# Will this change to a Trainium2 kernel pass its check?

The kernel runs 3 model parts in a row (sana, mpt1b, qwenmoe) on the 8 cores of one Trainium2 chip. It is written with Tile and Bass and kept as a source tree under src/, which a build step joins into one file. The check builds it, runs it in the instruction-level simulator with the race detector on, and compares the outputs with a reference. The source before the change passes.

## The change

~~~diff
--- a/src/common/gains.py
+++ b/src/common/gains.py
@@ -1,17 +1,21 @@
 from src.common.consts import BF, F32, P
 from src.common.ticks import wait
 class Gains:
-    def __init__(self, e, c, shelf, small, vectors):
-        nc, pe, v = e.nc, e.nc.tensor, e.nc.vector
-        n, long = 16 * len(vectors), [name for name, x in vectors if x.shape[0] > 2048]
+    def __init__(self, e, shelf, name, vectors):
+        self.name, self.vectors = name, vectors
+        n = self.n = 16 * len(vectors)
+        long = self.long = [name for name, x in vectors if x.shape[0] > 2048]
         self.col = {name: 16 * i for i, (name, _) in enumerate(vectors)}
         self.tail = {name: n + 2 * i for i, name in enumerate(long)}
-        rows = shelf.put("gain_rows", [n, P], BF, 0, 0)
-        ends = shelf.put("gain_ends", [1, len(long), 192], BF, 0, 0)
-        small.put("gains", [(rows[self.col[m]:self.col[m] + 16, :], x[0:2048].rearrange("(k p) -> k p", p=P)) for m, x in vectors])
-        small.put("gain_ends", [(ends[:, i, :], dict(vectors)[m][2048:2240].unsqueeze(0)) for i, m in enumerate(long)])
-        self.f, self.b = shelf.put("gains_f", [P, P], F32, 0, 5), shelf.put("gains_b", [P, P], BF, 0, 5)
-        small.wait(pe, "gains", "gain_ends")
+        cols = n + 2 * len(long)
+        self.f, self.b = shelf.put(f"{name}_f", [P, cols], F32, 0, 5), shelf.put(f"{name}_b", [P, cols], BF, 0, 5)
+    def load(self, e, rows, ends):
+        self.rows, self.ends = rows, ends
+        e.stream.put(self.name, [(rows[self.col[m]:self.col[m] + 16, :], x[0:2048].rearrange("(k p) -> k p", p=P)) for m, x in self.vectors]
+                     + [(ends[:, i, :], dict(self.vectors)[m][2048:2240].unsqueeze(0)) for i, m in enumerate(self.long)])
+    def turn(self, e, c):
+        pe, v, n, long, rows, ends = e.nc.tensor, e.nc.vector, self.n, self.long, self.rows, self.ends
+        e.stream.wait(pe, self.name)
         wait(pe, (e.dve, c.made))
         main, rest = e.turns.take(pe), e.side.take(pe)
         pe.transpose(main.bf16[:, 0:n], rows[:], c.ident[0:n, 0:n])
--- a/src/common/outputs.py
+++ b/src/common/outputs.py
@@ -1,19 +1,36 @@
-from src.common.consts import BF, P
+from concourse.replica_groups import get_cc_xor_peer_info
 from src.common.ticks import Tick, wait
-class Output:
-    def __init__(self, e, name, rows, cols):
-        self.e, self.buf = e, e.nc.dram_tensor(f"{name}_all", [rows, cols], BF)
+ENGINES = 4
+def few(mask):
+    bits = [i for i in range(16) if mask >> i & 1][:ENGINES]
+    return sum(1 << i for i in bits)
+class Home:
+    def __init__(self, e, name):
+        self.e = e
         self.sent, self.arrive = Tick(e.tc, f"{name}_sent"), Tick(e.tc, f"{name}_here", fresh=True)
-    def send(self, row, rows, parts, ready):
+    def send(self, dst, src, ready):
         g = self.e.nc.gpsimd
         wait(g, *ready)
-        for src, first, n in parts:
-            dst = self.buf[row:row + rows, first:first + n]
-            op = g.remote_dma_broadcast_einops(dst, src, remote_sem=self.arrive.sem, local_sem=self.sent.sem, repeat="R p n -> S p (R n)")
-            self.arrive.n += op.ins.remote_sem_inc()
-            self.sent.n += g.remote_dma_broadcast_local_sem_inc
+        for arm in g.switch_core_id(n=128):
+            r = arm.logical % 8
+            peer = get_cc_xor_peer_info(arm.logical, r)
+            g.remote_dma(dst[:, r], src, self.arrive.sem, self.sent.sem, peer.peer_pid, peer.peer_routing_id, few(peer.peer_dma_mask))
+            if r:
+                g.sem_inc(self.arrive.sem, 8 * ENGINES)
+        self.sent.n += ENGINES
+        self.arrive.n += 8 * ENGINES
     def finish(self):
         wait(self.e.nc.gpsimd, self.arrive.at(), self.sent.at())
-    def store(self, queue, out):
-        queue.dma_start(out=out[:, :], in_=self.buf[:, :])
+class Spread:
+    def __init__(self, e, name):
+        self.e = e
+        self.sent, self.arrive = Tick(e.tc, f"{name}_sent"), Tick(e.tc, f"{name}_here", fresh=True)
+    def send(self, dst, src, ready):
+        g = self.e.nc.gpsimd
+        wait(g, *ready)
+        op = g.remote_dma_broadcast_einops(dst, src, remote_sem=self.arrive.sem, local_sem=self.sent.sem, repeat="R p n -> S p R n")
+        self.arrive.n += op.ins.remote_sem_inc()
+        self.sent.n += g.remote_dma_broadcast_local_sem_inc
+    def finish(self):
+        wait(self.e.nc.gpsimd, self.arrive.at(), self.sent.at())
 
--- a/src/mpt1b/order.py
+++ b/src/mpt1b/order.py
@@ -1,9 +1,9 @@
-from src.common.consts import P
 from src.mpt1b import attend, columns, mlp, prepare, qkv
 from src.qwenmoe import prepare as qprep
 def attention(k, x):
     e, c, m = k.e, k.c, k.m
-    Gm = prepare.make_G(e, m, k.gains, "mpt1b_g_m", [m.G_read])
+    Gm = prepare.make_G(e, m, k.more, "mpt1b_g_m", [m.G_read])
+    load = lambda *pieces: [prepare.load_down(e, m, k.ins, i, k.free_sana if i == 0 else [e.pe.at()]) for i in pieces]
     QK, T, S, X, here, M, C, x2 = {}, {}, {}, {}, {}, {}, {}, {}
     def scored(t):
         T[t] = qkv.turned(e, c, m, t, QK[t])
@@ -14,6 +14,7 @@
     for t in range(3):
         M[t] = columns.merged(e, c, m, t, x[t])
         QK[t] = qkv.queries_keys(e, c, m, t, x[t], k.gw_qkv, M[t], [lambda: scored(t - 1)] if t else [])
+        load(2 * t, 2 * t + 1)
         qkv.values(e, m, t, M[t], [lambda: mixed(t - 1)] if t else [])
     scored(2)
     gw = prepare.fold(e, m, "up", [Gm])
@@ -25,22 +26,25 @@
     mixed(2)
     residual(1, lambda: send(0))
     residual(2, lambda: send(1))
-    qprep.load_values(e, k.q, k.ins, [e.pe.at()])
-    k.keys = [qprep.turn_keys(e, c, k.q, i) for i in range(8)][6:]
+    load(6, 7)
     send(2)
+    k.y0.finish()
     return x2, gw
 def first_tile(k, x2, gw):
-    e, c, m = k.e, k.c, k.m
-    k.M = [columns.merged(e, c, m, 3 + t, x2[t]) for t in range(3)]
+    e, c, m, q = k.e, k.c, k.m, k.q
+    qprep.load_keys(e, q, k.ins, [])
+    qprep.small_loads(e, q, k.ins, [])
+    qprep.load_values(e, q, k.ins, [])
+    k.M = [columns.merged(e, c, m, 3 + t, x2[t]) for t in range(1)]
     k.H = {0: mlp.hidden(e, c, m, 0, x2[0], gw, k.M[0])}
-    for part in k.y0_parts:
-        k.y0.send(*part)
+    e.nc.scalar.preload_act_table_set(k.ROOTS)
+    k.M += [columns.merged(e, c, m, 3 + t, x2[t]) for t in (1, 2)]
     here = mlp.parts(e, m, 0, mlp.turned(e, c, m, 0, k.H[0]))
     k.H[1] = mlp.hidden(e, c, m, 1, x2[1], gw, k.M[1])
-    k.read = [e.pe.at()]
+    k.keys = [qprep.turn_keys(e, c, q, i) for i in range(8)][6:]
     return last(k, 0, here)
 def last(k, t, here):
     y = mlp.summed(k.e, k.c, k.m, t, here)
-    k.y1.send(P * t, P, [(k.m.y1[:, t, :], 0, 2048)], [y])
+    k.y1.send(k.m.y1_all[t][:], k.m.y1[:, t, :], [y])
     return y
 
--- a/src/mpt1b/plan.py
+++ b/src/mpt1b/plan.py
@@ -6,12 +6,13 @@
         a, self.mine = e.arena, mine
         self.w_qkv = a.place("mw_qkv", "M", 0, [P, KT, 3 * COLS], BF, 0, 3)
         self.w_o = a.place("mw_o", "M", 24576, [P, KT, COLS], BF, 0, 3)
-        self.w_up = a.place("mw_up", "D", 0, [P, KT, HIDDEN], BF, 1, 5)
+        self.w_up = a.place("mw_up", "D", 0, [P, KT, HIDDEN], BF, 1, 4)
         self.w_down = a.place("mw_down", "E", 0, [P, HT, D], BF, 3, 5)
         self.xT = [a.place(f"mxT{t}", "XT", 4608 * (5 + t), [P, KT, P], BF, 3, 3) for t in range(TILES)]
-        self.x2T = [a.place(f"mx2T{t}", "XT", 4608 * (5 + t), [P, KT, P], BF, 4, 4 + t // 2) for t in range(TILES)]
+        self.x2T = [a.place(f"mx2T{t}", "XT", 4608 * (5 + t), [P, KT, P], BF, 4, 4) for t in range(TILES)]
         self.mixT = [a.place(f"mmixT{t}", "XT", 4608 * (1 + t), [P, KT, P], BF, 3, 3) for t in range(TILES)]
-        self.got = [a.place(f"mgot{t}", "XT", 4608 * (1 + t), [P, 8, COLS], BF, 4, 5) for t in range(TILES)]
+        self.got = [a.place(f"mgot{t}", "XT", 4608 * (1 + t), [P, 8, COLS], BF, 4, 5 if t else 4) for t in range(TILES)]
+        self.y1_all = [a.place(f"y1_all{t}", "XT", 4608 * i, [P, 8, COLS], BF, 5, 5) for t, i in enumerate((5, 1, 7))]
         self.part = [a.place(f"mpart{i}", "XT", 4608 * 4 * i, [P, D], BF, 4, 5) for i in range(2)]
         s = Shelf(a, "D", 40960)
         self.qkN = [s.put(f"mqkN{i}", [P, 2 * COLS], BF, 3, 3) for i in range(2)]
--- a/src/mpt1b/prepare.py
+++ b/src/mpt1b/prepare.py
@@ -5,10 +5,10 @@
 from src.mpt1b.config import COLS, HIDDEN, HIDE, KT, ROWS, SCALE, T
 def rows_of(dst, w):
     return (dst, w[:, :].rearrange("(k p) n -> p k n", p=P))
-def small_loads(e, m, I, small):
-    here = bass.ds(e.nc.scalar.snap(e.nc.scalar.partition_id() * COLS), COLS)
-    small.put("m_own", [(m.own[:, i, :], I[f"mpt1b_{g}"][here].unsqueeze(0).to_broadcast((P, COLS))) for i, g in enumerate(("g_a", "g_m"))])
-    small.put("m_slope", [(m.slope_bf[:], I["mpt1b_slope"][:].unsqueeze(0).to_broadcast((P, 2)))])
+def small_loads(e, m, I):
+    here = bass.ds(e.nc.sync.snap(e.cuts.pid * COLS), COLS)
+    e.stream.put("m_own", [(m.own[:, i, :], I[f"mpt1b_{g}"][here].unsqueeze(0).to_broadcast((P, COLS))) for i, g in enumerate(("g_a", "g_m"))]
+                 + [(m.slope_bf[:], I["mpt1b_slope"][:].unsqueeze(0).to_broadcast((P, 2)))])
 def load_attention(e, m, I):
     for i, n in enumerate("qkv"):
         e.stream.put(f"m_{n}", [rows_of(m.w_qkv[:, :, COLS * i:COLS * i + COLS], I[f"mpt1b_w_{n}"])])
@@ -26,14 +26,14 @@
     m.md_free, m.up_loads, m.down_loads = [(e.dve, k)] * 3, [], []
     m.xc_free, m.qkN_free, m.hid_free, m.hidT_free, m.part_free = ([none] * 2 for _ in range(5))
     m.p_free, m.pT_free = [none] * 2, [none] * 2
-def alibi(e, m, small, ready):
+def alibi(e, m, ready):
     g, v = e.nc.gpsimd, e.nc.vector
     wait(g, *ready)
     a = e.pool.mark(g.iota(m.gap[:], pattern=[[1, T]], base=-256, channel_multiplier=-1, allow_small_or_imprecise_dtypes=True))
     b = e.pool.mark(g.memset(m.hide[:], 0.0))
     wait(g, (e.pool, b))
     b = e.pool.mark(g.affine_select(out=m.hide[:], in_=m.hide[:], compare_op=ALU.is_ge, fill=HIDE, base=0, pattern=[[-1, P]], channel_multiplier=1))
-    small.wait(v, "m_slope")
+    e.stream.wait(v, "m_own")
     wait(v, (e.pool, b), *ready)
     k = e.dve.mark(v.tensor_scalar(out=m.slope[:, 2:4], in0=m.slope_bf[:], scalar1=1.0 / SCALE, scalar2=None, op0=ALU.mult))
     wait(v, (e.dve, k))
--- a/src/qwenmoe/order.py
+++ b/src/qwenmoe/order.py
@@ -2,8 +2,8 @@
 from src.qwenmoe import attend, rope, tokens
 def attention(k, x):
     e, c, q = k.e, k.c, k.q
-    ready, root = tokens.scaled(e, c, q, k.gains, x, k.read)
-    z = tokens.projected(e, q, k.small, ready, root)
+    ready, root = tokens.scaled(e, c, q, k.more, x, k.read)
+    z = tokens.projected(e, q, ready, root)
     qT, new = rope.query(e, c, q, rope.rotated(e, q, z))
     wait(e.nc.tensor, k.keys[0])
     sc = attend.scores(e, c, q, k.keys[1], qT)
--- a/src/qwenmoe/plan.py
+++ b/src/qwenmoe/plan.py
@@ -4,8 +4,8 @@
 class Plan:
     def __init__(self, e):
         a = e.arena
-        self.keys = a.place("qkeys", "W", 0, [P, PAIRS, 2, P], BF, 3, 5)
-        self.w_q = a.place("qw_q", "W", 16384, [P, KT, COLS], BF, 3, 5)
+        self.keys = a.place("qkeys", "W", 0, [P, PAIRS, 2, P], BF, 4, 5)
+        self.w_q = a.place("qw_q", "W", 16384, [P, KT, COLS], BF, 4, 5)
         self.vals = a.place("qvals", "M", 0, [P, PAIRS, 2, P], BF, 4, 5)
         self.w_kv = a.place("qw_kv", "M", 16384, [P, KT, 2, COLS], BF, 4, 5)
         self.w_o = a.place("qw_o", "D", 32768, [P, KT, COLS], BF, 1, 5)
@@ -19,7 +19,7 @@
         self.mine = s.put("qmine", [P, 2, B], BF, 4, 5)
         self.xT = s.put("qxT", [P, KT, B], BF, 4, 5)
         self.mixT = s.put("qmixT", [P, KT, B], BF, 4, 5)
-        s = Shelf(a, "XT", 4608 * 5)
+        s = Shelf(a, "D")
         self.xg = s.put("qxg", [P, KT, B], BF, 5, 5)
         self.sq = s.put("qsq", [P, KT, B], BF, 5, 5)
         self.sc = s.put("qsc", [B, 2, S + 1], F32, 5, 5)
@@ -28,11 +28,11 @@
         self.qb = s.put("qqb", [B, 2, P], BF, 5, 5)
         self.qT = s.put("qqT", [P, 2, B], BF, 5, 5)
         self.red = s.put("qred", [B, 16], F32, 5, 5)
-        s = Shelf(a, "XT", 4608 * 6)
         self.p = s.put("qp", [B, 2, S + 1], F32, 5, 5)
         self.pb = s.put("qpb", [B, 2, S + 2], BF, 5, 5)
         self.vn = s.put("qvn", [B, 2, P], BF, 5, 5)
         self.dg = s.put("qdg", [B, 2, B], BF, 5, 5)
         self.y2 = s.put("qy2", [B, COLS], BF, 5, 5)
         self.mix = s.put("qmix", [P, 2, B], BF, 5, 5)
+        self.y2_all = a.place("y2_all", "XT", 4608 * 6, [B, 8, COLS], BF, 5, 5)
 
--- a/src/qwenmoe/prepare.py
+++ b/src/qwenmoe/prepare.py
@@ -5,9 +5,9 @@
     return (dst, w[:, :].rearrange("(k p) n -> p k n", p=P))
 def cache(dst, x):
     return (dst[:].rearrange("p i j e -> p i (j e)"), x[:, :, :, :].rearrange("b h (p j) e -> p (b h) (j e)", j=2))
-def small_loads(e, q, I, small, after):
-    small.put("q_b", [(q.b3[:, COLS * i:COLS * i + COLS], I[f"qwenmoe_b_{n}"][:].unsqueeze(0).to_broadcast((B, COLS))) for i, n in enumerate("qkv")], after)
-    small.put("q_cs", [(q.cs[:, i, :], I[f"qwenmoe_{n}"][:, :].to_broadcast((B, 64))) for i, n in enumerate(("cos", "sin"))])
+def small_loads(e, q, I, after):
+    e.stream.put("q_b", [(q.b3[:, COLS * i:COLS * i + COLS], I[f"qwenmoe_b_{n}"][:].unsqueeze(0).to_broadcast((B, COLS))) for i, n in enumerate("qkv")], after)
+    e.stream.put("q_cs", [(q.cs[:, i, :], I[f"qwenmoe_{n}"][:, :].to_broadcast((B, 64))) for i, n in enumerate(("cos", "sin"))])
 def load_keys(e, q, I, after):
     e.stream.put("q_keys", [cache(q.keys, I["qwenmoe_k_past"])], after)
     e.stream.put("q_q", [rows_of(q.w_q[:], I["qwenmoe_w_q"])])
--- a/src/qwenmoe/tokens.py
+++ b/src/qwenmoe/tokens.py
@@ -28,11 +28,11 @@
     bank.free = ((e.act, a),)
     wait(s, (e.act, a))
     return (e.dve, k), (e.act, e.act.mark(s.activation(out=rstd, in_=ln, func=ACT.Exp, scale=-0.5)))
-def projected(e, q, small, ready, root):
+def projected(e, q, ready, root):
     nc, pe, v = e.nc, e.nc.tensor, e.nc.vector
     e.stream.wait(pe, "q_q", "q_k", "q_v")
     wait(pe, ready)
-    small.wait(v, "q_b", "q_cs")
+    e.stream.wait(v, "q_b", "q_cs")
     qk, val = e.acc.take(pe), e.acc.take(pe)
     for out, w in ((qk.f32[0:B, 0:256], lambda k: q.w_q[:, k, :]), (qk.f32[0:B, 256:512], lambda k: q.w_kv[:, k, 0, :]), (val.f32[0:B, 0:256], lambda k: q.w_kv[:, k, 1, :])):
         for k in range(KT):
--- a/src/sana/inputs.py
+++ b/src/sana/inputs.py
@@ -17,7 +17,7 @@
 def turned(e, c, p, gains, t, ready):
     nc, pe, xn, out = e.nc, e.nc.tensor, p.xn[t % 2], p.xt[4 + t]
     wait(pe, (e.dve, ready))
-    for lo, hi in ((0, 8), (8, 16), (16, KT)):
+    for lo, hi in ((0, 7), (7, 13), (13, KT)):
         bank = e.wide.take(pe)
         for k in range(lo, hi):
             src = xn[:, P * k:P * k + P] if k < 16 else xn[:, 2048:2240].rearrange("p (f j) -> p f j", j=2)[:, :, k - 16]
--- a/src/sana/mix.py
+++ b/src/sana/mix.py
@@ -5,7 +5,7 @@
 def mixed(e, c, p, t, ready):
     nc, pe, v, s = e.nc, e.nc.tensor, e.nc.vector, e.nc.scalar
     wait(pe, *ready)
-    banks = e.acc.take(pe), e.acc.take(pe)
+    banks = e.side.take(pe), e.side.take(pe)
     for i, bank in enumerate(banks):
         for g, rows, first, n, at in PIECES:
             last = pe.matmul(bank.f32[0:n, at:at + P], p.bd[0:rows, g, i, first:first + n], p.qT[0:rows, t, g, :], start=True, stop=True)
--- a/src/sana/order.py
+++ b/src/sana/order.py
@@ -1,4 +1,3 @@
-from src.common.consts import P
 from src.mpt1b import columns, prepare as mprep
 from src.qwenmoe import prepare as qprep
 from src.sana import inputs, mix, mlp, prepare, qkv, state
@@ -10,9 +9,10 @@
         T[t] = inputs.turned(e, c, p, k.gains, t, N[t])
         if t < 3:
             N[t + 1] = inputs.normed(e, c, p, t + 1)
-    ready(0), head("k", 0), ready(1), head("k", 1), head("v", 0), head("v", 1)
-    for t in (2, 3):
-        ready(t), head("k", t), head("v", t)
+    ready(0), head("k", 0, lambda: ready(1)), k.more.turn(e, c)
+    G = prepare.make_G(e, p, k.more)
+    head("k", 1), head("v", 0), head("v", 1, lambda: ready(2))
+    head("k", 2, lambda: ready(3)), head("v", 2), head("k", 3), head("v", 3)
     turned = lambda t: qT.__setitem__(t, state.queries(e, c, p, t, A["q", t]))
     mixed = lambda t: here.__setitem__(t, mix.mixed(e, c, p, t, [bd, qT[t]]))
     here = {}
@@ -21,22 +21,21 @@
     head("q", 1, lambda: turned(0))
     head("q", 2, lambda: mixed(0), lambda: turned(1))
     head("q", 3, lambda: mixed(1), lambda: turned(2))
-    mixed(2), turned(3)
     k.phase0 = [e.pe.at()]
-    G = prepare.make_G(e, p, k.gains)
+    e.stream.wait(e.nc.tensor, "s_b_out")
     k.gw = mlp.fold_up(e, p, [G])
-    mixed(3)
+    mixed(2), turned(3), mixed(3)
     return here
 def tail(k, here):
     e, c, p, m = k.e, k.c, k.p, k.m
     load = lambda i: mprep.load_up(e, m, k.ins, i, k.phase0 if i == 0 else [e.pe.at()])
-    k.small.wait(e.nc.vector, "s_gm", "s_xo")
+    e.stream.wait(e.nc.vector, "s_xo", "m_own")
     C, x2, M, H, hid, x = {}, {}, {}, {}, {}, {}
     send = lambda t: x2.__setitem__(t, mlp.send_residual(e, c, p, t, C[t]))
     for t in range(4):
         C[t] = mlp.residual(e, c, p, t, here[t], [lambda: send(t - 1)] if t else [])
         load(t)
-    k.alibi = mprep.alibi(e, m, k.small, k.phase0)
+    k.alibi = mprep.alibi(e, m, k.phase0)
     M = {t: mlp.merged(e, c, p, t, x2[t]) for t in range(2)}
     sent = lambda t: hid.__setitem__(t, mlp.send_hidden(e, c, p, t, H[t]))
     for t in range(4):
@@ -45,22 +44,17 @@
         if t == 1:
             e.nc.scalar.preload_act_table_set(k.ROOTS)
             M |= {t: mlp.merged(e, c, p, t, x2[t]) for t in (2, 3)}
-    Ga = mprep.make_G(e, m, k.gains, "mpt1b_g_a", [])
-    k.small.wait(e.nc.vector, "m_own")
+    qprep.load_out(e, k.q, k.ins, [e.pe.at()])
+    Ga = mprep.make_G(e, m, k.more, "mpt1b_g_a", [])
     gone = lambda t: x.__setitem__(t, columns.send(e, c, m, t, m.xT[t], C[t]))
     for t in range(4):
         y = mlp.output(e, c, p, t, hid[t], [lambda: gone(t - 2)] if t > 1 else [lambda: sent(3)] if t == 0 else [])
-        k.y0_parts.append((P * t, P, [(p.y0[:, t, 0:256], 0, 2048), (p.y0[:, t, 256:280], 2048, 192)], [y]))
         if t > 0:
             C[t - 1] = columns.centred(e, m, t - 1, p.y0[:, t, 0:256], y)
     e.nc.scalar.preload_act_table_set(k.ROOTS)
-    free = [e.pe.at(), e.act.at(), e.dve.at(), *(s.at() for s in e.exchange.sent)]
-    for i in range(8):
-        mprep.load_down(e, m, k.ins, i, free if i == 0 else [])
-    qprep.load_out(e, k.q, k.ins, [])
-    qprep.load_keys(e, k.q, k.ins, [])
-    qprep.small_loads(e, k.q, k.ins, k.small, [e.pe.at()])
+    k.free_sana = [e.pe.at(), e.act.at(), e.dve.at(), *(s.at() for s in e.exchange.sent)]
     k.gw_qkv = mprep.fold(e, m, "qkv", [Ga])
     gone(2)
+    k.y0.send(p.y0_all, p.y0[:], [y])
     return x
 
--- a/src/sana/plan.py
+++ b/src/sana/plan.py
@@ -27,6 +27,8 @@
         self.bd = t.put("sbd", [P, 3, 2, P], BF, 1, 1)
         self.den = [t.put(f"sden{i}", [P, 512], F32, 1, 1) for i in range(2)]
         self.b_qkv = t.put("sb_qkv", [1, 3, HEADS], BF, 0, 0)
+        self.gain_rows, self.gain_ends = t.put("sgain_rows", [32, P], BF, 0, 0), t.put("sgain_ends", [1, 2, 192], BF, 0, 0)
+        self.more_rows, self.more_ends = t.put("smore_rows", [80, P], BF, 0, 0), t.put("smore_ends", [1, 2, 192], BF, 0, 0)
         self.bn = [t.put(f"sbn{i}", [P, 5, 6], F32, 0, 0) for i in range(2)]
         t = Shelf(a, "E", s.offset)
         self.x2 = t.put("sx2", [P, TILES, COLS], F32, 2, 2)
@@ -36,4 +38,5 @@
         self.gw = t.put("sgw", [P, COLS], BF, 2, 2)
         self.mine = [small.put(f"mine{i}", [P, 2, P], BF, 1, 5) for i in range(4)]
         self.y0 = small.put("y0", [P, TILES, COLS], BF, 2, 3)
+        self.y0_all = a.place("y0_all", "W", 0, [P, 8, TILES, COLS], BF, 3, 3)
 
--- a/src/sana/prepare.py
+++ b/src/sana/prepare.py
@@ -1,26 +1,22 @@
 from src.common.consts import ALU
 from src.common.ticks import wait
-from src.sana.config import TILES
 from src.sana.loads import Slices, columns, matrix, mix_order, row, split
-def start_loads(e, p, I, small):
-    nc = e.nc
-    cuts = Slices(nc, nc.sync)
-    e.cuts = cuts
+def first_loads(e, p, I, gains):
+    nc, put = e.nc, e.stream.put
+    cuts = e.cuts = Slices(nc, nc.sync)
     xs = I["sana_x"][:, :].rearrange("(t p) d -> p t d", p=128)
-    put, mat = e.stream.put, lambda m: e.stream.put(f"s_{m}", matrix(p.w[m], I[f"sana_w_{m}"], cuts.heads))
+    mat = lambda m: put(f"s_{m}", matrix(p.w[m], I[f"sana_w_{m}"], cuts.heads))
     tile = lambda t: put(f"x{t}", [(p.x[:, t, :], xs[:, t, :])])
-    tile(0), mat("k"), tile(1), mat("v"), tile(2), tile(3), mat("q")
-    here = Slices(nc, nc.scalar)
-    small.put("s_b_qkv", [(p.b_qkv[:, i, :], I[f"sana_b_{m}"][here.heads].unsqueeze(0)) for i, m in enumerate("qkv")])
-    small.put("s_b_out", [x for i, m in enumerate(("o", "mup", "mdown")) for x in row(p.b_out[:, i, :], I[f"sana_b_{m}"], here)])
-    small.put("s_gm", row(p.gm[:], I["sana_g_m"], here))
-    small.put("s_xo", columns(p.xo, I["sana_x"], here))
+    tile(0), gains.load(e, p.gain_rows, p.gain_ends), mat("k"), tile(1)
+    put("s_b_qkv", [(p.b_qkv[:, i, :], I[f"sana_b_{m}"][cuts.heads].unsqueeze(0)) for i, m in enumerate("qkv")])
+    mat("v"), tile(2), tile(3), mat("q")
 def late_loads(e, p, I):
     zero = e.dve.mark(e.nc.vector.memset(p.w["o"][0:64, 14, :], 0.0))
-    e.stream.put("s_o", mix_order(p.w["o"], I["sana_w_o"], e.cuts))
+    e.stream.put("s_b_out", [x for i, m in enumerate(("o", "mup", "mdown")) for x in row(p.b_out[:, i, :], I[f"sana_b_{m}"], e.cuts)])
+    e.stream.put("s_o", mix_order(p.w["o"], I["sana_w_o"], e.cuts), [(e.dve, zero)])
+    e.stream.put("s_xo", columns(p.xo, I["sana_x"], e.cuts) + row(p.gm[:], I["sana_g_m"], e.cuts))
     for m in ("mup", "mdown"):
         e.stream.put(f"s_{m}", split(p.w[m], I[f"sana_w_{m}"], e.cuts))
-    return e.dve, zero
 def make_G(e, p, gains):
     g, pool = e.nc.gpsimd, e.pool
     g.memset(p.own[:], 1.0)
--- a/src/sana/qkv.py
+++ b/src/sana/qkv.py
@@ -5,7 +5,7 @@
 def head_columns(e, c, p, m, t, ready, meanwhile=()):
     nc, h = e.nc, p.xt[4 + t]
     dst = {"q": p.qN, "k": p.kN, "v": p.vN}[m][:, t, :]
-    e.stream.wait(nc.tensor, f"s_{m}")
+    e.stream.wait(nc.tensor, f"s_{m}", "s_b_qkv")
     wait(nc.tensor, *ready)
     bank = e.acc.take(nc.tensor)
     out = bank.f32[:, 0:HEADS]
--- a/src/schedule.py
+++ b/src/schedule.py
@@ -3,63 +3,71 @@
 from src.common.consts import Consts
 from src.common.env import Env
 from src.common.gains import Gains
-from src.common.outputs import Output
-from src.common.stream import Stream
+from src.common.outputs import Home, Spread
 from src.mpt1b import mlp as mmlp, order as mpt1b, prepare as mprep
 from src.mpt1b.plan import Plan as MptPlan
 from src.qwenmoe import attend as qattend, order as qwenmoe, tokens
 from src.qwenmoe.plan import Plan as QwenPlan
 from src.sana import order as sana, prepare
 from src.sana.plan import Plan as SanaPlan
-VECTORS = ("sana_g_a", "sana_b_a", "sana_g_m", "sana_b_m", "mpt1b_g_a", "mpt1b_g_m", "qwenmoe_g_a")
+FIRST = ("sana_g_a", "sana_b_a")
+MORE = ("sana_g_m", "sana_b_m", "mpt1b_g_a", "mpt1b_g_m", "qwenmoe_g_a")
 class Stack:
     ROOTS = "natural_log_exp_and_others"
     def __init__(self, tc, es, ins):
         self.ins, self.e = ins, Env(tc, es)
-        self.shelf, self.y0_parts = Shelf(self.e.arena, "S"), []
-        self.y0, self.y1, self.y2 = (Output(self.e, n, r, d) for n, r, d in (("y0", 512, 2240), ("y1", 384, 2048), ("y2", 16, 2048)))
+        self.shelf = Shelf(self.e.arena, "S")
+        self.y0, self.y1, self.y2 = Home(self.e, "y0"), Spread(self.e, "y1"), Spread(self.e, "y2")
     def start(self):
         e, ins = self.e, self.ins
         e.nc.scalar.preload_act_table_set(self.ROOTS)
-        self.small = Stream(e.tc, e.nc.scalar, "small", 8)
         self.c = Consts(e, self.shelf)
-        self.gains = Gains(e, self.c, self.shelf, self.small, [(n, ins[n]) for n in VECTORS])
-        self.p = SanaPlan(e, self.shelf)
-        self.m = MptPlan(e, self.shelf, self.p.mine)
-        self.q = QwenPlan(e)
+        self.gains, self.more = (Gains(e, self.shelf, n, [(v, ins[v]) for v in vs]) for n, vs in (("gains", FIRST), ("more_gains", MORE)))
+        p = self.p = SanaPlan(e, self.shelf)
+        self.m, self.q = MptPlan(e, self.shelf, p.mine), QwenPlan(e)
         self.q.ident16 = self.c.ident[0:16, 0:16]
-        prepare.start_loads(e, self.p, ins, self.small)
-        prepare.late_loads(e, self.p, ins)
-        mprep.small_loads(e, self.m, ins, self.small)
+        prepare.first_loads(e, p, ins, self.gains)
+        self.more.load(e, p.more_rows, p.more_ends)
+        prepare.late_loads(e, p, ins)
+        mprep.small_loads(e, self.m, ins)
         mprep.load_attention(e, self.m, ins)
-        prepare.clear(e, self.p)
+        prepare.clear(e, p)
         mprep.start(e, self.m)
-        self.small.wait(e.nc.tensor, "s_b_qkv", "s_b_out")
-    def layers(self):
+        self.gains.turn(e, self.c)
+    def first(self):
+        self.x2, self.gw = mpt1b.attention(self, sana.tail(self, sana.attention(self)))
+        self.e.exchange.finish()
+    def second(self):
         e, c, m, q = self.e, self.c, self.m, self.q
-        x = sana.tail(self, sana.attention(self))
-        x2, gw = mpt1b.attention(self, x)
-        y = mpt1b.first_tile(self, x2, gw)
+        y = mpt1b.first_tile(self, self.x2, self.gw)
         x = tokens.handed_over(e, c, q, m.y1, y)
-        H = self.H[1], mmlp.hidden(e, c, m, 2, x2[2], gw, self.M[2])
+        H = self.H[1], mmlp.hidden(e, c, m, 2, self.x2[2], self.gw, self.M[2])
+        self.read = [e.pe.at()]
         e.nc.scalar.preload_act_table_set(self.ROOTS)
         mix = qwenmoe.attention(self, x)
         here = [mmlp.parts(e, m, t, mmlp.turned(e, c, m, t, H[t - 1])) for t in (1, 2)]
         y = qattend.output(e, c, q, mix)
-        self.y2.send(0, 16, [(q.y2[:], 0, 2048)], [y])
+        self.y2.send(q.y2_all[:], q.y2[:], [y])
         for t in (1, 2):
             mpt1b.last(self, t, here[t - 1])
-    def finish(self):
-        for y in (self.y0, self.y1, self.y2):
-            y.finish()
+        self.y1.finish()
+        self.y2.finish()
         self.e.exchange.finish()
 def run(tc, ins, outs):
+    nc = tc.nc
     with ExitStack() as es:
         k = Stack(tc, es, ins)
-        with tc.tile_critical(name="stack"):
+        with tc.tile_critical(name="first"):
             k.start()
-            k.layers()
-            k.finish()
-        for y, out in zip((k.y0, k.y1, k.y2), outs):
-            y.store(tc.nc.sync, out)
+            k.first()
+        y0 = outs[0][:, :].rearrange("(t p) d -> p t d", p=128)
+        with tc.If(nc.sync.partition_id() == 0):
+            for r in range(8):
+                nc.sync.dma_start(out=y0[:, :, 256 * r:256 * r + 256], in_=k.p.y0_all[:, r, :, 0:256])
+                nc.sync.dma_start(out=y0[:, :, 2048 + 24 * r:2072 + 24 * r], in_=k.p.y0_all[:, r, :, 256:280])
+        with tc.tile_critical(name="second"):
+            k.second()
+        for t in range(3):
+            nc.sync.dma_start(out=outs[1][128 * t:128 * t + 128, :].rearrange("p (r n) -> p r n", r=8), in_=k.m.y1_all[t][:])
+        nc.sync.dma_start(out=outs[2][:, :].rearrange("p (r n) -> p r n", r=8), in_=k.q.y2_all[:])
 
~~~

## Review

The change moves output gathering into SBUF tiles and splits one critical section into two. The first question is which files src/ holds and what the environment, arena and tick helpers are called.

~~~text
$ wc -l src/*
    1 src/NAME
  206 src/build.py
   40 src/common/arena.py
   20 src/common/banks.py
   27 src/common/consts.py
   17 src/common/env.py
   23 src/common/exchange.py
   37 src/common/gains.py
   34 src/common/norm.py
   18 src/common/outputs.py
   20 src/common/project.py
   20 src/common/stream.py
   13 src/common/ticks.py
    8 src/common/turn.py
   11 src/main.py
   56 src/mpt1b/attend.py
   24 src/mpt1b/columns.py
    8 src/mpt1b/config.py
   63 src/mpt1b/mlp.py
   45 src/mpt1b/order.py
   45 src/mpt1b/plan.py
   65 src/mpt1b/prepare.py
   37 src/mpt1b/qkv.py
   78 src/qwenmoe/attend.py
    5 src/qwenmoe/config.py
   11 src/qwenmoe/order.py
   37 src/qwenmoe/plan.py
   31 src/qwenmoe/prepare.py
   27 src/qwenmoe/rope.py
   45 src/qwenmoe/tokens.py
    7 src/sana/config.py
   41 src/sana/inputs.py
   31 src/sana/loads.py
   32 src/sana/mix.py
   84 src/sana/mlp.py
   65 src/sana/order.py
   38 src/sana/plan.py
   48 src/sana/prepare.py
   22 src/sana/qkv.py
   31 src/sana/state.py
   64 src/schedule.py
 1535 total
~~~

The list shows placement likely in src/common/arena.py, 40 lines. The next question is how Arena.place and Shelf.put assign bytes and lifetimes, and what is done when two tiles share bytes.

~~~text
$ cat -n src/common/arena.py | sed -n '1,40p'
1	from concourse import mybir
2	REGIONS = {}
3	_top = 0
4	for _name, _bytes in (
5	    ("XT", 8 * 4608),
6	    ("D", 57984),
7	    ("W", 30240),
8	    ("M", 32768),
9	    ("E", 32768),
10	    ("S", 22112),
11	):
12	    REGIONS[_name] = (_top, _bytes)
13	    _top += _bytes
14	class Arena:
15	    def __init__(self, nc, es):
16	        self.nc, self.placed = nc, []
17	        self.base = -(-nc.sbuf_base // 32) * 32
18	        assert self.base + _top <= nc.sbuf_usable_end, (self.base, _top)
19	        es.enter_context(nc.sbuf_tensor("arena", [128, self.base + _top - nc.sbuf_base], mybir.dt.uint8))
20	    def place(self, name, region, offset, shape, dtype, first, last):
21	        size = mybir.dt.size(dtype)
22	        for n in shape[1:]:
23	            size *= n
24	        start, room = REGIONS[region]
25	        assert offset % 32 == 0 and offset + size <= room, (name, offset, size, room)
26	        lo, hi = start + offset, start + offset + size
27	        for other, a, b, f, l in self.placed:
28	            assert hi <= a or b <= lo or last < f or l < first, f"{name} and {other} share bytes"
29	        self.placed.append((name, lo, hi, first, last))
30	        return self.nc.alloc_sbuf_tensor_at(name, list(shape), dtype, offset=self.base + lo)
31	class Shelf:
32	    def __init__(self, arena, region, offset=0):
33	        self.arena, self.region, self.offset = arena, region, offset
34	    def put(self, name, shape, dtype, first, last):
35	        t = self.arena.place(name, self.region, self.offset, shape, dtype, first, last)
36	        size = mybir.dt.size(dtype)
37	        for n in shape[1:]:
38	            size *= n
39	        self.offset += -(-size // 32) * 32
40	        return t
~~~

Arena.place asserts region room and refuses two tiles sharing bytes when their declared phases overlap, so declared phases matter. The next question is where src/sana/plan.py places its tiles and in which phases.

~~~text
$ cat -n src/sana/plan.py | sed -n '1,38p'
1	from src.common.arena import Shelf
2	from src.common.consts import BF, F32, P
3	from src.sana.config import COLS, D, HEADS, KT, TILES
4	class Plan:
5	    def __init__(self, e, small):
6	        a = e.arena
7	        self.w = {m: a.place(f"sw_{m}", "D", 10368 * i, [P, KT, HEADS], BF, 0, 0) for i, m in enumerate("kvq")}
8	        self.x = a.place("sx", "D", 31104, [P, TILES, D], BF, 0, 0)
9	        self.xn = [a.place(f"sxn{i}", "D", 49024 + 4480 * i, [P, D], BF, 0, 0) for i in range(2)]
10	        self.w |= {m: a.place(f"sw_{m}", "W", 10080 * i, [P, KT, COLS], BF, 0, 2) for i, m in enumerate(("o", "mup", "mdown"))}
11	        self.xt = [a.place(f"xt{i}", "XT", 4608 * i, [P, KT, P], BF, 0, 2) for i in range(8)]
12	        s = Shelf(a, "E")
13	        self.b_out = s.put("sb_out", [1, 3, COLS], BF, 0, 2)
14	        self.xo = s.put("sxo", [P, TILES, COLS], BF, 0, 2)
15	        self.gm = s.put("sgm", [P, COLS], BF, 0, 2)
16	        self.rest = [s.put(f"srest{i}", [16, 2, P], BF, 1, 2) for i in range(4)]
17	        self.G = s.put("sG", [P, KT, 32], BF, 0, 2)
18	        self.own = s.put("sown", [P, 8], F32, 0, 2)
19	        self.pick = s.put("spick", [1, 32], BF, 0, 2)
20	        self.stat = [s.put(f"sstat{i}", [P, 8], F32, 0, 2) for i in range(4)]
21	        self.tmp = [s.put(f"stmp{i}", [P, 8], F32, 0, 2) for i in range(4)]
22	        self.stats = [s.put(f"sstats{i}", [P, 8, 8], F32, 0, 2) for i in range(4)]
23	        self.md = [s.put(f"smd{i}", [P, P], BF, 0, 2) for i in range(4)]
24	        t = Shelf(a, "E", s.offset)
25	        self.kN, self.vN, self.qN = (t.put(f"s{m}N", [P, TILES, HEADS], BF, 0, 1) for m in "kvq")
26	        self.qT = t.put("sqT", [P, TILES, 3, P], BF, 0, 1)
27	        self.bd = t.put("sbd", [P, 3, 2, P], BF, 1, 1)
28	        self.den = [t.put(f"sden{i}", [P, 512], F32, 1, 1) for i in range(2)]
29	        self.b_qkv = t.put("sb_qkv", [1, 3, HEADS], BF, 0, 0)
30	        self.bn = [t.put(f"sbn{i}", [P, 5, 6], F32, 0, 0) for i in range(2)]
31	        t = Shelf(a, "E", s.offset)
32	        self.x2 = t.put("sx2", [P, TILES, COLS], F32, 2, 2)
33	        self.xc = [t.put(f"sxc{i}", [P, COLS], BF, 2, 2) for i in range(2)]
34	        self.hid = [t.put(f"shid{i}", [P, COLS], BF, 2, 2) for i in range(2)]
35	        self.rows = [t.put(f"srows{i}", [P, P], BF, 2, 2) for i in range(4)]
36	        self.gw = t.put("sgw", [P, COLS], BF, 2, 2)
37	        self.mine = [small.put(f"mine{i}", [P, 2, P], BF, 1, 5) for i in range(4)]
38	        self.y0 = small.put("y0", [P, TILES, COLS], BF, 2, 3)
~~~

The arena lines show the phase-overlap assertion and the region sizes. This look asks where src/mpt1b/plan.py places its tiles, on the side before the change, in regions D, E, XT and M.

~~~text
$ cat -n src/mpt1b/plan.py | sed -n '1,45p'
1	from src.common.arena import Shelf
2	from src.common.consts import BF, F32, P
3	from src.mpt1b.config import COLS, D, HIDDEN, HT, KT, T, TILES
4	class Plan:
5	    def __init__(self, e, small, mine):
6	        a, self.mine = e.arena, mine
7	        self.w_qkv = a.place("mw_qkv", "M", 0, [P, KT, 3 * COLS], BF, 0, 3)
8	        self.w_o = a.place("mw_o", "M", 24576, [P, KT, COLS], BF, 0, 3)
9	        self.w_up = a.place("mw_up", "D", 0, [P, KT, HIDDEN], BF, 1, 5)
10	        self.w_down = a.place("mw_down", "E", 0, [P, HT, D], BF, 3, 5)
11	        self.xT = [a.place(f"mxT{t}", "XT", 4608 * (5 + t), [P, KT, P], BF, 3, 3) for t in range(TILES)]
12	        self.x2T = [a.place(f"mx2T{t}", "XT", 4608 * (5 + t), [P, KT, P], BF, 4, 4 + t // 2) for t in range(TILES)]
13	        self.mixT = [a.place(f"mmixT{t}", "XT", 4608 * (1 + t), [P, KT, P], BF, 3, 3) for t in range(TILES)]
14	        self.got = [a.place(f"mgot{t}", "XT", 4608 * (1 + t), [P, 8, COLS], BF, 4, 5) for t in range(TILES)]
15	        self.part = [a.place(f"mpart{i}", "XT", 4608 * 4 * i, [P, D], BF, 4, 5) for i in range(2)]
16	        s = Shelf(a, "D", 40960)
17	        self.qkN = [s.put(f"mqkN{i}", [P, 2 * COLS], BF, 3, 3) for i in range(2)]
18	        self.vN = s.put("mvN", [P, TILES, COLS], BF, 3, 3)
19	        self.qkT = s.put("mqkT", [P, 4, T], BF, 3, 3)
20	        self.s = [s.put(f"ms{h}", [P, T], F32, 3, 3) for h in range(2)]
21	        self.p = [s.put(f"mp{h}", [P, T], BF, 3, 3) for h in range(2)]
22	        self.pT = [s.put(f"mpT{h}", [P, T], BF, 3, 3) for h in range(2)]
23	        self.bias = s.put("mbias", [P, 2, T], F32, 1, 3)
24	        s = Shelf(a, "D", 40960)
25	        self.hid = [s.put(f"mhid{i}", [P, HIDDEN], BF, 4, 5) for i in range(2)]
26	        self.hidT = [s.put(f"mhidT{i}", [P, HT, P], BF, 4, 5) for i in range(2)]
27	        self.gap = a.place("mgap", "D", 40960, [P, T], F32, 1, 1)
28	        self.hide = a.place("mhide", "D", 40960 + 1536, [P, P], F32, 1, 1)
29	        s = small
30	        self.x2 = s.put("mx2", [P, TILES, COLS], F32, 3, 5)
31	        self.y1 = s.put("my1", [P, TILES, COLS], BF, 4, 5)
32	        self.xc = [s.put(f"mxc{i}", [P, COLS], BF, 2, 4) for i in range(2)]
33	        self.own = s.put("mown", [P, 2, COLS], BF, 0, 4)
34	        self.slope_bf = s.put("mslope_bf", [P, 2], BF, 0, 2)
35	        self.slope = s.put("mslope", [P, 4], F32, 0, 2)
36	        self.stat = [s.put(f"mstat{i}", [P, 8], F32, 2, 4) for i in range(2 * TILES)]
37	        self.stats = [s.put(f"mstats{i}", [P, 8, 8], F32, 2, 4) for i in range(2 * TILES)]
38	        self.tmp = [s.put(f"mtmp{i}", [P, 8], F32, 2, 5) for i in range(2 * TILES)]
39	        self.red = [s.put(f"mred{h}", [P, 8], F32, 3, 3) for h in range(2)]
40	        self.md = [s.put(f"mmd{i}", [P, P], BF, 0, 4) for i in range(TILES)]
41	        self.rows = [s.put(f"mrows{i}", [P, P], BF, 2, 5) for i in range(2 * TILES)]
42	        self.G = s.put("mG", [P, 17, 32], BF, 0, 4)
43	        s = Shelf(a, "W", 24576)
44	        self.gw_qkv = s.put("mgw_qkv", [P, 3 * COLS], BF, 3, 3)
45	        self.gw_up = s.put("mgw_up", [P, HIDDEN], BF, 3, 5)
~~~

This look asks where src/qwenmoe/plan.py places its tiles before the change, in regions W, M, D and XT.

~~~text
$ cat -n src/qwenmoe/plan.py | sed -n '1,37p'
1	from src.common.arena import Shelf
2	from src.common.consts import BF, F32, P
3	from src.qwenmoe.config import B, COLS, KT, PAIRS, S
4	class Plan:
5	    def __init__(self, e):
6	        a = e.arena
7	        self.keys = a.place("qkeys", "W", 0, [P, PAIRS, 2, P], BF, 3, 5)
8	        self.w_q = a.place("qw_q", "W", 16384, [P, KT, COLS], BF, 3, 5)
9	        self.vals = a.place("qvals", "M", 0, [P, PAIRS, 2, P], BF, 4, 5)
10	        self.w_kv = a.place("qw_kv", "M", 16384, [P, KT, 2, COLS], BF, 4, 5)
11	        self.w_o = a.place("qw_o", "D", 32768, [P, KT, COLS], BF, 1, 5)
12	        s = Shelf(a, "W", 28160)
13	        self.b3 = s.put("qb3", [B, 3 * COLS], BF, 3, 5)
14	        self.cs = s.put("qcs", [B, 2, 64], BF, 3, 5)
15	        s = Shelf(a, "D", 49152)
16	        self.qkv = s.put("qqkv", [B, 3 * COLS], F32, 4, 5)
17	        self.rot = s.put("qrot", [B, 4, 2, 64], F32, 4, 5)
18	        self.sin = s.put("qsin", [B, 4, 2, 64], F32, 4, 5)
19	        self.mine = s.put("qmine", [P, 2, B], BF, 4, 5)
20	        self.xT = s.put("qxT", [P, KT, B], BF, 4, 5)
21	        self.mixT = s.put("qmixT", [P, KT, B], BF, 4, 5)
22	        s = Shelf(a, "XT", 4608 * 5)
23	        self.xg = s.put("qxg", [P, KT, B], BF, 5, 5)
24	        self.sq = s.put("qsq", [P, KT, B], BF, 5, 5)
25	        self.sc = s.put("qsc", [B, 2, S + 1], F32, 5, 5)
26	        self.st = s.put("qst", [P, 2, 2, B], F32, 5, 5)
27	        self.pT = s.put("qpT", [P, 2, 2, B], BF, 5, 5)
28	        self.qb = s.put("qqb", [B, 2, P], BF, 5, 5)
29	        self.qT = s.put("qqT", [P, 2, B], BF, 5, 5)
30	        self.red = s.put("qred", [B, 16], F32, 5, 5)
31	        s = Shelf(a, "XT", 4608 * 6)
32	        self.p = s.put("qp", [B, 2, S + 1], F32, 5, 5)
33	        self.pb = s.put("qpb", [B, 2, S + 2], BF, 5, 5)
34	        self.vn = s.put("qvn", [B, 2, P], BF, 5, 5)
35	        self.dg = s.put("qdg", [B, 2, B], BF, 5, 5)
36	        self.y2 = s.put("qy2", [B, COLS], BF, 5, 5)
37	        self.mix = s.put("qmix", [P, 2, B], BF, 5, 5)
~~~

The plans show y0_all (17920 bytes at W 0) over sw_o, sw_mup and later qkeys, y1_all over mx2T and mgot0, and qxg over mw_up. Open hazards: remote writes over those tiles, y0 stores against qkeys loads, tick reuse across the two criticals. The printed plans leave semaphores unseen so far. This look asks how src/common/exchange.py sends, counts and finishes, since the change runs exchange.finish twice.

~~~text
$ cat -n src/common/exchange.py | sed -n '1,23p'
1	from src.common.ticks import Tick, wait
2	class Exchange:
3	    def __init__(self, tc, slots=4):
4	        self.tc, self.g = tc, tc.nc.gpsimd
5	        self.sent = [Tick(tc, f"sent{i}") for i in range(slots)]
6	        self.turn = 0
7	    def slot(self, *engines):
8	        i = self.turn % len(self.sent)
9	        self.turn += 1
10	        for eng in engines:
11	            wait(eng, self.sent[i].at())
12	        return i
13	    def send(self, name, parts, slot, ready):
14	        arrive = Tick(self.tc, f"arrive_{name}", fresh=True)
15	        wait(self.g, *ready)
16	        for dst, src, how, pattern in parts:
17	            op = self.g.remote_dma_broadcast_einops(dst, src, remote_sem=arrive.sem, local_sem=self.sent[slot].sem, **{how: pattern})
18	            arrive.n += op.ins.remote_sem_inc()
19	            self.sent[slot].n += self.g.remote_dma_broadcast_local_sem_inc
20	        return arrive.at()
21	    def finish(self):
22	        for tick in self.sent:
23	            wait(self.g, tick.at())
~~~

Exchange.finish waits on the sent ticks without clearing them. This look asks what docs/ say of tile_critical, its entry and exit and the memory it tracks.

~~~text
$ grep -rnE 'tile_critical|fresh=True|critical section|alloc_sbuf_tensor_at' docs
(library or docs, not printed)
~~~

The grep over docs pointed to programming-models/02-tile.md lines 118 to 160, on bodies, edges and aliases of critical sections. The question is what orders two sections and the plain DMA reads between them, and what a section does at its edges.

~~~text
$ cat -n docs/trainium-docs/programming-models/02-tile.md | sed -n '114,170p'
(library or docs, not printed)
~~~

For a section without done=, the page 02-tile.md says that, unless told otherwise, the engines that the body uses all hold at the entry for, among others, those DMAs on Tile's semaphores that Tile scheduled earlier in the context, and that after the exit a conflicting access by default waits for the engines of the body; DMAs started in the body are left to the kernel. This look asks what src/mpt1b/mlp.py reads and writes in hidden, turned, parts and summed, for mgot0, mx2T and mw_up.

~~~text
$ cat -n src/mpt1b/mlp.py | sed -n '1,63p'
1	from src.common.consts import ACT, ALU
2	from src.common.project import project
3	from src.common.ticks import wait
4	from src.common.turn import turn
5	from src.mpt1b.columns import rows
6	from src.mpt1b.config import COLS, HT, ROWS, TILES
7	def hidden(e, c, m, t, arrived, gw, marks, meanwhile=()):
8	    nc, pe, s, r = e.nc, e.nc.tensor, e.nc.scalar, []
9	    i = TILES + t
10	    e.stream.wait(pe, *m.up_loads)
11	    wait(pe, arrived)
12	    for half in range(2):
13	        lo = 512 * half
14	        bank = e.acc.take(pe)
15	        def closing():
16	            wait(pe, gw, r[0])
17	            return [(m.rows[i][:], m.gw_up[:, lo:lo + 512])]
18	        last = project(pe, bank.f32, lambda k: m.x2T[t][:, k, :], lambda k: m.w_up[:, k, lo:lo + 512], ROWS, closing,
19	                       meanwhile if half else [lambda: r.append(rows(e, c, m, i, marks))])
20	        wait(s, (e.pe, e.pe.mark(last)), marks[1], m.hid_free[t % 2])
21	        k = e.act.mark(s.activation(out=m.hid[t % 2][:, lo:lo + 512], in_=bank.f32, func=ACT.Gelu_apprx_tanh, scale=m.tmp[i][:, 3:4]))
22	        bank.free = ((e.act, k),)
23	    return e.act, k
24	def turned(e, c, m, t, ready):
25	    hid = m.hid[t % 2]
26	    bank, mark = turn(e, c, [(hid[:, 128 * j:128 * j + 128], 128) for j in range(HT)], [ready])
27	    m.hid_free[t % 2] = mark
28	    v = e.nc.vector
29	    wait(v, mark, m.hidT_free[t % 2])
30	    k = e.dve.mark(v.tensor_copy(m.hidT[t % 2][:].rearrange("p j t -> p (j t)"), bank.bf16))
31	    bank.free = ((e.dve, k),)
32	    return e.dve, k
33	def parts(e, m, t, ready):
34	    nc, pe = e.nc, e.nc.tensor
35	    e.stream.wait(pe, *m.down_loads)
36	    part, marks = m.part[t % 2], []
37	    wait(pe, ready)
38	    slot = e.exchange.slot()
39	    for n in range(4):
40	        bank = e.acc.take(pe)
41	        for k in range(HT):
42	            last = pe.matmul(bank.f32, m.hidT[t % 2][:, k, :], m.w_down[:, k, 512 * n:512 * n + 512], start=k == 0, stop=k == HT - 1)
43	        mark = e.pe.mark(last)
44	        eng, tick, copy = (nc.scalar, e.act, nc.scalar.copy) if n % 2 else (nc.vector, e.dve, nc.vector.tensor_copy)
45	        wait(eng, (e.pe, mark), m.part_free[t % 2])
46	        k = tick.mark(copy(part[:, 512 * n:512 * n + 512], bank.f32))
47	        bank.free = ((tick, k),)
48	        marks.append((tick, k))
49	    m.hidT_free[t % 2] = (e.pe, mark)
50	    here = e.exchange.send(f"part{t}", [(m.got[t][:], part[:], "rearrange", "R p (S n) -> S p R n")], slot, marks[2:])
51	    m.part_free[t % 2] = e.exchange.sent[slot].at()
52	    return here
53	def summed(e, c, m, t, arrived):
54	    nc, pe, v = e.nc, e.nc.tensor, e.nc.vector
55	    wait(pe, arrived)
56	    bank = e.acc.take(pe)
57	    out = bank.f32[:, 0:COLS]
58	    for r in range(8):
59	        last = pe.matmul(out, c.ident[:], m.got[t][:, r, :], start=r == 0, stop=r == 7)
60	    wait(v, (e.pe, e.pe.mark(last)))
61	    k = e.dve.mark(v.tensor_tensor(out=m.y1[:, t, :], in0=out, in1=m.x2[:, t, :], op=ALU.add))
62	    bank.free = ((e.dve, k),)
63	    return e.dve, k
~~~

mpt1b/mlp.py shows PE reads mgot and mx2T. Tick order in sana remains open. This look asks what output and fold_up in src/sana/mlp.py wait for.

~~~text
$ cat -n src/sana/mlp.py | sed -n '1,80p'
1	from src.common.consts import ACT, ALU
2	from src.common.norm import centre, merge, turn_rows
3	from src.common.project import column_sums, project
4	from src.common.ticks import wait
5	from src.common.turn import turn
6	from src.sana.config import COLS, EPS_COL, MIX_ROWS, ROWS
7	def pieces(x):
8	    rest = x[:, 256:280].rearrange("p (f j) -> p f j", j=2)
9	    return [(x[:, 0:128], 128), (x[:, 128:256], 128), (rest[:, :, 0], 12), (rest[:, :, 1], 12)]
10	def out_of_bank(e, p, bank, turned, engine, tick):
11	    slot = e.exchange.slot(engine)
12	    wait(engine, turned)
13	    copy = engine.copy if engine is e.nc.scalar else engine.tensor_copy
14	    copy(p.mine[slot][:], bank.bf16[:, 0:256].rearrange("p (j t) -> p j t", j=2))
15	    m = tick.mark(copy(p.rest[slot][0:12], bank.bf16[0:12, 256:512].rearrange("p (j t) -> p j t", j=2)))
16	    bank.free = ((tick, m),)
17	    return slot, (tick, m)
18	def spread(p, slot, dst):
19	    return [(dst[:, 0:16, :], p.mine[slot][:], "repeat", "R p j t -> S p (R j) t"),
20	            (dst[0:96, 16:18, :], p.rest[slot][0:12], "repeat", "R p j t -> S (R p) j t")]
21	def residual(e, c, p, t, arrived, meanwhile=()):
22	    nc, v, src = e.nc, e.nc.vector, p.xt[t]
23	    e.stream.wait(nc.tensor, "s_o")
24	    wait(nc.tensor, arrived)
25	    bank = e.acc.take(nc.tensor)
26	    out = bank.f32[:, 0:COLS]
27	    last = project(nc.tensor, out, lambda k: src[:, k, :], lambda k: p.w["o"][:, k, :], MIX_ROWS,
28	                   [(c.ones[0:1, :], p.b_out[:, 0, :])], meanwhile)
29	    wait(v, (e.pe, e.pe.mark(last)))
30	    m = e.dve.mark(v.tensor_tensor(out=p.x2[:, t, :], in0=out, in1=p.xo[:, t, :], op=ALU.add))
31	    bank.free = ((e.dve, m),)
32	    wait(v, (e.dve, m), p.xc_free[t % 2])
33	    return centre(e, p.x2[:, t, :], p.stat[t], p.xc[t % 2][:], p.gm[:])
34	def send_residual(e, c, p, t, centred):
35	    bank, turned = turn(e, c, pieces(p.xc[t % 2]), [(e.dve, centred)])
36	    p.xc_free[t % 2] = turned
37	    slot, m = out_of_bank(e, p, bank, turned, e.nc.scalar, e.act)
38	    stats = (p.stats[t][:], p.stat[t][:], "repeat", "R p s -> S p R s")
39	    return e.exchange.send(f"x2{t}", [stats, *spread(p, slot, p.xt[4 + t])], slot, [m, (e.dve, centred)])
40	def fold_up(e, p, ready):
41	    nc = e.nc
42	    e.stream.wait(nc.tensor, "s_mup")
43	    wait(nc.tensor, *ready)
44	    bank = e.side.take(nc.tensor)
45	    out = bank.f32[:, 0:COLS]
46	    last = column_sums(nc.tensor, out, p.G, lambda k: p.w["mup"][:, k, :], ROWS, [(p.pick[:], p.b_out[:, 1, :])])
47	    wait(nc.vector, (e.pe, e.pe.mark(last)))
48	    m = e.dve.mark(nc.vector.tensor_copy(p.gw[:], out))
49	    bank.free = ((e.dve, m),)
50	    return e.dve, m
51	def merged(e, c, p, t, arrived):
52	    wait(e.nc.vector, arrived)
53	    return merge(e, p.stats[t][:], c.eps[:, EPS_COL:EPS_COL + 1], p.tmp[t], p.md[t][:], p.tmp[t][:, 3:4], True)
54	def hidden(e, c, p, t, arrived, gw, marks, meanwhile=()):
55	    nc, src, rows = e.nc, p.xt[4 + t], []
56	    wait(nc.tensor, arrived)
57	    bank = e.acc.take(nc.tensor)
58	    out = bank.f32[:, 0:COLS]
59	    def closing():
60	        wait(nc.tensor, gw, rows[0])
61	        return [(p.rows[t][:], p.gw[:])]
62	    last = project(nc.tensor, out, lambda k: src[:, k, :], lambda k: p.w["mup"][:, k, :], ROWS, closing,
63	                   [*meanwhile, lambda: rows.append(turn_rows(e, c, p.md[t][:], p.rows[t][:], marks))])
64	    wait(nc.scalar, (e.pe, e.pe.mark(last)), marks[1], p.hid_free[t % 2])
65	    m = e.act.mark(nc.scalar.activation(out=p.hid[t % 2][:], in_=out, func=ACT.Gelu_apprx_tanh, scale=p.tmp[t][:, 3:4]))
66	    bank.free = ((e.act, m),)
67	    return e.act, m
68	def send_hidden(e, c, p, t, ready):
69	    bank, turned = turn(e, c, pieces(p.hid[t % 2]), [ready])
70	    p.hid_free[t % 2] = turned
71	    slot, m = out_of_bank(e, p, bank, turned, e.nc.vector, e.dve)
72	    return e.exchange.send(f"hid{t}", spread(p, slot, p.xt[t]), slot, [m])
73	def output(e, c, p, t, arrived, meanwhile=()):
74	    nc, v, src = e.nc, e.nc.vector, p.xt[t]
75	    e.stream.wait(nc.tensor, "s_mdown")
76	    wait(nc.tensor, arrived)
77	    bank = e.acc.take(nc.tensor)
78	    out = bank.f32[:, 0:COLS]
79	    last = project(nc.tensor, out, lambda k: src[:, k, :], lambda k: p.w["mdown"][:, k, :], ROWS,
80	                   [(c.ones[0:1, :], p.b_out[:, 2, :])], meanwhile)
~~~

The phase-5 tiles now share D with mw_up, so their first writers matter. This look asks what src/qwenmoe/tokens.py writes and waits for in handed_over and scaled.

~~~text
$ cat -n src/qwenmoe/tokens.py | sed -n '1,45p'
1	from src.common.consts import ACT, ALU, P
2	from src.common.ticks import wait
3	from src.common.turn import turn
4	from src.qwenmoe.config import B, COLS, D, EPS_COL, KT
5	def handed_over(e, c, q, y1, ready):
6	    bank, mark = turn(e, c, [(y1[0:32, 0, P * j:P * j + P], P) for j in range(2)], [ready])
7	    v = e.nc.vector
8	    wait(v, mark)
9	    src = bank.bf16[:, 0:256].rearrange("p (j t) -> p j t", j=2)[:, :, 0:32].rearrange("p j (b two) -> p j b two", two=2)
10	    k = e.dve.mark(v.tensor_copy(q.mine[:], src[:, :, :, 1]))
11	    bank.free = ((e.dve, k),)
12	    slot = e.exchange.slot()
13	    return e.exchange.send("qx", [(q.xT[:], q.mine[:], "repeat", "R p j b -> S p (R j) b")], slot, [(e.dve, k)])
14	def scaled(e, c, q, gains, arrived, free):
15	    nc, v, s = e.nc, e.nc.vector, e.nc.scalar
16	    wait(v, arrived, *free)
17	    a = e.dve.mark(v.tensor_tensor(out=q.sq[:], in0=q.xT[:], in1=q.xT[:], op=ALU.mult))
18	    i = gains.col["qwenmoe_g_a"]
19	    g = gains.f[:, i:i + KT].unsqueeze(2).to_broadcast((P, KT, B))
20	    k = e.dve.mark(v.tensor_tensor(out=q.xg[:], in0=q.xT[:], in1=g, op=ALU.mult))
21	    bank = e.side.take(nc.tensor)
22	    wait(nc.tensor, (e.dve, a))
23	    for i in range(KT):
24	        last = nc.tensor.matmul(bank.f32[0:B, 0:1], q.sq[:, i, :], c.ones[:, 0:1], start=i == 0, stop=i == KT - 1)
25	    wait(s, (e.pe, e.pe.mark(last)))
26	    ln, rstd = q.red[:, 0:1], q.red[:, 1:2]
27	    a = e.act.mark(s.activation(out=ln, in_=bank.f32[0:B, 0:1], func=ACT.Ln, bias=c.eps[0:B, EPS_COL:EPS_COL + 1], scale=1.0 / D))
28	    bank.free = ((e.act, a),)
29	    wait(s, (e.act, a))
30	    return (e.dve, k), (e.act, e.act.mark(s.activation(out=rstd, in_=ln, func=ACT.Exp, scale=-0.5)))
31	def projected(e, q, small, ready, root):
32	    nc, pe, v = e.nc, e.nc.tensor, e.nc.vector
33	    e.stream.wait(pe, "q_q", "q_k", "q_v")
34	    wait(pe, ready)
35	    small.wait(v, "q_b", "q_cs")
36	    qk, val = e.acc.take(pe), e.acc.take(pe)
37	    for out, w in ((qk.f32[0:B, 0:256], lambda k: q.w_q[:, k, :]), (qk.f32[0:B, 256:512], lambda k: q.w_kv[:, k, 0, :]), (val.f32[0:B, 0:256], lambda k: q.w_kv[:, k, 1, :])):
38	        for k in range(KT):
39	            last = pe.matmul(out, q.xg[:, k, :], w(k), start=k == 0, stop=k == KT - 1)
40	    wait(v, (e.pe, e.pe.mark(last)), root)
41	    rstd = q.red[:, 1:2]
42	    a = e.dve.mark(v.scalar_tensor_tensor(out=q.qkv[:, 0:512], in0=qk.f32[0:B], scalar=rstd, in1=q.b3[:, 0:512], op0=ALU.mult, op1=ALU.add))
43	    b = e.dve.mark(v.scalar_tensor_tensor(out=q.vn[:].rearrange("p h n -> p (h n)"), in0=val.f32[0:B, 0:256], scalar=rstd, in1=q.b3[:, 512:768], op0=ALU.mult, op1=ALU.add))
44	    qk.free, val.free = ((e.dve, a),), ((e.dve, b),)
45	    return e.dve, b
~~~

Tokens.scaled makes DVE wait for its free argument before sq and xg. The overlaps of y0_all with sw_mup and qkeys, of y1_all with mx2T and mgot0, and of qxg with mw_up look closed by an exchange, a tick or a section edge. The xor masks and the If form stay unread.

## Verdict

1. The change gathers outputs in SBUF, y0 on core 0 only, moves small loads to e.stream, splits the section and reuses D, W and XT bytes. Before, outputs went through DRAM.
2. y0_all covers W 0 to 17920 (8*4*280*2), over sw_o and sw_mup. y0 is sent after output tile 3, whose hidden exchange follows the sw_mup reads; sw_mdown starts at 20160. The y0 store stands before the second section and the qkeys load inside it; a section without done= by default makes each engine of its body wait at the entry for the DMAs on Tile's semaphores that Tile scheduled earlier in the context (02-tile.md).
3. y1_all0 replaces mx2T0, y1_all1 replaces mgot0, y1_all2 replaces mx2T2. A peer sends tile t only after part t of every core; hidden precedes each part, and y1 tile 0 is sent before part 1 on gpsimd.
4. y2_all replaces mx2T1; a peer likely sends it after a mix exchange, which follows hidden(2). attend.py was not read.
5. qxg and qsq lie over mw_up; scaled waits on k.read, the PE tick after hidden(2).
6. Home counts 8*4 arrivals, by eight sends on core 0 and by sem_inc elsewhere. Still open: whether each mask has four engines, the If form, and whether y0 is compared on core 0 alone. These weigh most and likely hold, so the kernel passes.

Forecast: passes.

## The check

~~~text
tile_stack_sana_mpt1b_qwenmoe.py: 39 modules, 1396 lines
Relative error of output 0 in the simulator: 2.703e-03
Relative error of output 1 in the simulator: 4.014e-03
Relative error of output 2 in the simulator: 4.846e-03
1 passed
~~~

## What the pass rests on

The run passed with all three outputs close, so four engines per peer, the If form and core 0 as home of y0 held. The guard to be tried next is the arrive wait before the y0 store. What do the docs say of how the race detector orders a remote write with a later local read?

~~~text
$ grep -rnE 'race detector.*(remote|DMA|arriv)|(remote|DMA|arriv).*race detector|RaceCondition' docs
(library or docs, not printed)
~~~

This look asks where src/ calls finish, so that a second wait on the y0 arrivals is either found or ruled out.

~~~text
$ grep -rnE 'finish\(|\.arrive|y0_all' src
src/mpt1b/order.py:31:    k.y0.finish()
src/sana/order.py:58:    k.y0.send(p.y0_all, p.y0[:], [y])
src/sana/plan.py:41:        self.y0_all = a.place("y0_all", "W", 0, [P, 8, TILES, COLS], BF, 3, 3)
src/schedule.py:39:        self.e.exchange.finish()
src/schedule.py:53:        self.y1.finish()
src/schedule.py:54:        self.y2.finish()
src/schedule.py:55:        self.e.exchange.finish()
src/schedule.py:66:                nc.sync.dma_start(out=y0[:, :, 256 * r:256 * r + 256], in_=k.p.y0_all[:, r, :, 0:256])
src/schedule.py:67:                nc.sync.dma_start(out=y0[:, :, 2048 + 24 * r:2072 + 24 * r], in_=k.p.y0_all[:, r, :, 256:280])
src/common/outputs.py:10:        self.sent, self.arrive = Tick(e.tc, f"{name}_sent"), Tick(e.tc, f"{name}_here", fresh=True)
src/common/outputs.py:17:            g.remote_dma(dst[:, r], src, self.arrive.sem, self.sent.sem, peer.peer_pid, peer.peer_routing_id, few(peer.peer_dma_mask))
src/common/outputs.py:19:                g.sem_inc(self.arrive.sem, 8 * ENGINES)
src/common/outputs.py:21:        self.arrive.n += 8 * ENGINES
src/common/outputs.py:22:    def finish(self):
src/common/outputs.py:23:        wait(self.e.nc.gpsimd, self.arrive.at(), self.sent.at())
src/common/outputs.py:27:        self.sent, self.arrive = Tick(e.tc, f"{name}_sent"), Tick(e.tc, f"{name}_here", fresh=True)
src/common/outputs.py:31:        op = g.remote_dma_broadcast_einops(dst, src, remote_sem=self.arrive.sem, local_sem=self.sent.sem, repeat="R p n -> S p R n")
src/common/outputs.py:32:        self.arrive.n += op.ins.remote_sem_inc()
src/common/outputs.py:34:    def finish(self):
src/common/outputs.py:35:        wait(self.e.nc.gpsimd, self.arrive.at(), self.sent.at())
src/common/exchange.py:21:    def finish(self):
~~~

The grep over src/ shows that Home.finish, called at order.py line 31, holds the one wait on the y0 arrivals, and schedule.py lines 66 and 67 read y0_all. That grep over docs did not show how the race detector orders a remote write with a later local read. Does the run fail once that wait keeps only sent?

Core 0 reads y0_all by plain DMAs between the two sections, while seven other cores write seven of its eight slots by remote DMA. The arrive count of 32 at outputs.py line 23 is what tells core 0 that those writes have landed; by 02-tile.md, in a section without done=, a DMA started in the body is left to the kernel to wait for. Without it, core 0 knows only that its own send has finished. The sync DMA reads should then race with the remote writes of the peers, although the bytes have likely landed in time, because the attention of MPT runs in between.

~~~diff
--- a/src/common/outputs.py
+++ b/src/common/outputs.py
@@ -20,7 +20,7 @@
         self.sent.n += ENGINES
         self.arrive.n += 8 * ENGINES
     def finish(self):
-        wait(self.e.nc.gpsimd, self.arrive.at(), self.sent.at())
+        wait(self.e.nc.gpsimd, self.sent.at())
 class Spread:
     def __init__(self, e, name):
         self.e = e
~~~

Data race: the race detector likely reports a RaceCondition on core 0 between a peer's remote DMA write to y0_all and the sync DMA read of y0_all at schedule.py line 66 or 67.

~~~text
tile_stack_sana_mpt1b_qwenmoe.py: 39 modules, 1396 lines
E   concourse.bass_interp.WorkerRaceCondition: Worker process crashed during simulation: 1 (exit code 1)
E   Worker 1 raised bass_rust.RaceCondition: Multi-core race on timed_kernel/y0_all_194: prior op issued by core 0, current op issued by core 0 (detected on core 0)
E   READ(timed_kernel/y0_all_194) without proper synchronization with prior op WRITE(timed_kernel/y0_all_194) that updates y0_here to 4, but this READ only waited on y0_here >= 0. The current op is SDMA packets on HWDGE queue of SP (qSPDynamicHW) engines 0,1,2,3,4,5,6,7,8,9,10,11,12,13,14,15 (#107 on engine 0).
E   Prior Instruction I-1855 :  PL RemoteDMAHostgenTriggerAnt out=[dt.bfloat16@timed_kernel/y0_all_194_set:[[8960, 128], [1, 1120]]] in=[dt.bfloat16@timed_kernel/y0_193_set:[[1120, 128], [1, 1120]]] local_sem_update=SyncUpdate(sync_type='semaphore', id=117, ant_name='y0_sent', update_mode='sem-add-imm', update_value=4, update_reg=None) dma_engine_masks=[15] alu_ops=[0] n_srcs=[1] n_dsts=[1] dst_core_ids=[4] dst_routing_ids=[0] dst_write_sems=[118] dst_write_sem_names=['y0_here'] src_core_ids=[256] src_read_sems=[256] src_read_sem_names=['']  layer=timed_kernel
E   Current Instruction I-2773 :  SP DMACopy wait:S[SP_sequencer_88]>=3 out=[dt.bfloat16@out_0_set:[[2240, 128], [286720, 4], [1, 256]]] in=[dt.bfloat16@timed_kernel/y0_all_194_set:[[8960, 128], [280, 4], [1, 256]]] queue=qSPDynamicHW mode=Copy oob_is_err=True cce_op=AluOpType.bypass single_packet=False ant_dge_precooked=True  update:S[DMAHW0_88]+=16 layer=timed_kernel
E   Prior WRITE AP: PhysicalAccessPattern(ap=[[8960, 128], [1, 1120]], offset=0, dtype=dt.bfloat16, dynamic_ap_info=None, memref='timed_kernel/y0_all_194', memsetref='timed_kernel/y0_all_194_set', shape_register=None, bass_ap=None)
E   Current READ AP: PhysicalAccessPattern(ap=[[8960, 128], [280, 4], [1, 256]], offset=0, dtype=dt.bfloat16, dynamic_ap_info=None, memref='timed_kernel/y0_all_194', memsetref='timed_kernel/y0_all_194_set', shape_register=None, bass_ap=None)
E   Shadow view of prior WRITE:1117
E   Shadow view of current READ:1358
E   Prior Instruction Traceback:
E     File "test_sim_stack_sana_mpt1b_qwenmoe.py", line 1161, in test_tile_stack_sana_mpt1b_qwenmoe
E       _rtest()
E     File "test_sim_stack_sana_mpt1b_qwenmoe.py", line 867, in test_tile_stack_sana_mpt1b_qwenmoe
E       _ret = tile_stack_sana_mpt1b_qwenmoe_kernel(tc, ins, outs)
E     File "src/main.py:11, in tile_stack_sana_mpt1b_qwenmoe_kernel
E       schedule__run(tc, ins, outs)
E     File "src/schedule.py:62, in schedule__run
E       k.first()
E     File "src/schedule.py:38, in first
E       self.x2, self.gw = mpt1b_order__attention(self, sana_order__tail(self, sana_order__attention(self)))
E     File "src/sana/order.py:58, in sana_order__tail
E       k.y0.send(p.y0_all, p.y0[:], [y])
E     File "src/common/outputs.py:17, in send
E       g.remote_dma(dst[:, r], src, self.arrive.sem, self.sent.sem, peer.peer_pid, peer.peer_routing_id, common_outputs__few(peer.peer_dma_mask))
E   Current Instruction Traceback:
E     File "test_sim_stack_sana_mpt1b_qwenmoe.py", line 1161, in test_tile_stack_sana_mpt1b_qwenmoe
E       _rtest()
E     File "test_sim_stack_sana_mpt1b_qwenmoe.py", line 867, in test_tile_stack_sana_mpt1b_qwenmoe
E       _ret = tile_stack_sana_mpt1b_qwenmoe_kernel(tc, ins, outs)
E     File "src/main.py:11, in tile_stack_sana_mpt1b_qwenmoe_kernel
E       schedule__run(tc, ins, outs)
E     File "src/schedule.py:66, in schedule__run
E       nc.sync.dma_start(out=y0[:, :, 256 * r:256 * r + 256], in_=k.p.y0_all[:, r, :, 0:256])
E   caused by RuntimeError: in instruction I-2773: OpDebugInfo(OpDebugInfoData { op_name: None, tensorizer_id: None, filename: Some("tile_stack_sana_mpt1b_qwenmoe.py"), lineno: Some(1378), bass_funcname: Some("schedule__run"), kernel_name: Some("test_tile_stack_sana_mpt1b_qwenmoe:timed_kernel"), 
1 failed
~~~

## Why

In the version that passed, each core's Home.send in src/common/outputs.py writes one slot of core 0's y0_all. Home.finish, called in src/mpt1b/order.py, makes gpsimd wait on y0_here and y0_sent before src/schedule.py stores y0_all on the sync queue. Taking only the y0_here wait away gave a RaceCondition at schedule.py line 66. The runs do not isolate the reuse of W, D and XT bytes, the side banks or the moved loads.

The forecast slipped in taking y0_sent as enough for core 0's own send: the reported write was issued by core 0, raises y0_here to 4, and raced although y0_sent was awaited.

In these runs the y0 store held where gpsimd had waited for y0's arrivals as well as its sends, and raced where only y0_sent was awaited.

Read before the verdict: src/common/arena.py:1-40, src/sana/plan.py:1-38, src/mpt1b/plan.py:1-45, src/qwenmoe/plan.py:1-37, src/common/exchange.py:1-23, docs/trainium-docs/programming-models/02-tile.md:114-170, src/mpt1b/mlp.py:1-63, src/sana/mlp.py:1-80, src/qwenmoe/tokens.py:1-45.
